# Will this change to a Trainium2 kernel pass its check?

The kernel runs 3 model parts in a row (aimv2, helium, llama1b) on the 8 cores of one Trainium2 chip. It is written with Tile and Bass and kept as a source tree under src/, which a build step joins into one file. The check builds it, runs it in the instruction-level simulator with the race detector on, and compares the outputs with a reference. The source before the change passes.

## The change

~~~diff
--- a/src/common/stream.py
+++ b/src/common/stream.py
@@ -1,5 +1,5 @@
-RING = 12
-WINDOW = 4
+RING = 8
+WINDOW = 3
 class Stream:
     def __init__(self, tc):
         self.tc, self.nc = tc, tc.nc
--- a/src/helium/loads.py
+++ b/src/helium/loads.py
@@ -6,12 +6,12 @@
     w, first = ((b.wqkv, 0), (b.wtwin, 1024))[half]
     for c, n, name in ((0, HEADS * P, "helium_w_q"), (HEADS * P, P, "helium_w_k"), (HEADS * P + P, P, "helium_w_v")):
         src = ins[name][first : first + 1024, :].rearrange("(k p) c -> p k c", p=P)
-        loads += pieces(w, w[:, :, c : c + n], src, 1024 // n)
+        loads.append((w, w[:, :, c : c + n], src))
     if half:
         for raw, name in ((b.cosn, "helium_cos"), (b.sinn, "helium_sin")):
             loads.append((raw, raw[:], ins[name][:, :].rearrange("(t p) c -> p t c", p=P)))
     k.stream.load("load_helium", loads, after=after)
 def load_back(k, b, after):
     src = k.ins["helium_w_o"][:, :].rearrange("(k p) c -> p k c", p=P)
-    k.stream.load("load_helium_o", pieces(b.wo, b.wo[:], src, 4), after=after)
+    k.stream.load("load_helium_o", pieces(b.wo, b.wo[:], src, 8), after=after)
 
--- a/src/llama1b/loads.py
+++ b/src/llama1b/loads.py
@@ -4,17 +4,17 @@
 def load_cache(k, c, which, after):
     tensor, name = {"k": (c.kc, "llama1b_k_past"), "v": (c.vc, "llama1b_v_past")}[which]
     src = k.ins[name][:, 0, :, :].rearrange("b (p t) e -> p b t e", p=P)
-    k.stream.load("load_cache", pieces(tensor, tensor[:], src, 4), after=after)
+    k.stream.load("load_cache", pieces(tensor, tensor[:], src, 8), after=after)
 def load_front(k, c, after):
     ins, loads = k.ins, []
     for first, n, name in ((0, HEADS * HEAD, "q"), (HEADS * HEAD, HEAD, "k"), ((HEADS + 1) * HEAD, HEAD, "v")):
         src = ins[f"llama1b_w_{name}"][:, :].rearrange("(k p) c -> p k c", p=P)
         for w, tiles in ((c.wqkv[0], slice(0, FIRST)), (c.wqkv[1], slice(FIRST, KT))):
-            loads += pieces(w, w[:, :, first : first + n], src[:, tiles, :], 1280 // n)
+            loads.append((w, w[:, :, first : first + n], src[:, tiles, :]))
     for raw, name in ((c.cosn, "cos"), (c.sinn, "sin")):
         loads.append((raw, raw[:], ins[f"llama1b_{name}"][0:1, :].to_broadcast([SEQS, 32])))
     k.stream.load("load_llama1b", loads, after=after)
 def load_back(k, c, after):
     src = k.ins["llama1b_w_o"][:, :].rearrange("(k p) c -> p k c", p=P)
-    k.stream.load("load_llama1b_o", pieces(c.wo, c.wo[:], src, 4), after=after)
+    k.stream.load("load_llama1b_o", pieces(c.wo, c.wo[:], src, 8), after=after)
 
~~~

## Review

The diff lowers RING from 12 to 8 and WINDOW from 4 to 3 in src/common/stream.py, and regroups loads handed to the stream. From that hunk: how do RING and WINDOW enter the choice of semaphores, the waits and the order of the streamed loads?

~~~text
$ cat -n src/common/stream.py | sed -n '1,60p'
1	RING = 12
2	WINDOW = 4
3	class Stream:
4	    def __init__(self, tc):
5	        self.tc, self.nc = tc, tc.nc
6	        self.ring = [tc.alloc_semaphore(f"load{i}") for i in range(RING)]
7	        self.total = [0] * RING
8	        self.next = 0
9	    def load(self, name, loads, queue="sync", after=()):
10	        done, count, engine, window = {}, {}, getattr(self.nc, queue), WINDOW if after else 0
11	        with self.tc.tile_critical(name=name, done=done):
12	            if after:
13	                engine.keepalive_nop([engine.lower_ap(t[:]) for t in after])
14	                done[self.ring[self.next % RING], 16] = [t[:] for t in after]
15	            listed = {(self.next + j) % RING for j in range(len(loads))}
16	            for tensor, dst, src in loads:
17	                i, behind = self.next % RING, (self.next - window) % RING
18	                if window:
19	                    engine.wait_ge(self.ring[behind], count.get(behind, 0 if behind in listed else self.total[behind]))
20	                self.next += 1
21	                count[i] = count.get(i, 0) + 16
22	                self.total[i] += 16
23	                engine.dma_start(dst, src).then_inc(self.ring[i], 16)
24	                done.setdefault((self.ring[i], count[i]), []).append(tensor[:])
25	def pieces(tensor, dst, src, step):
26	    n = dst.shape[1]
27	    return [(tensor, dst[:, i : min(i + step, n)], src[:, i : min(i + step, n)]) for i in range(0, n, step)]
~~~

A load takes ring slots in turn; with after it waits on the slot WINDOW back, without after line 10 sets window to 0 and line 18 skips that wait. Possible hazards: two unordered loads sharing one semaphore when a windowless list exceeds 8, and a cross-list reuse. From lines 9-19: which callers pass no after, and with which lists?

~~~text
$ grep -rnE 'stream\.load\(|pieces\(|Stream\(|RING|WINDOW|load_front\(|load_back\(|load_cache\(|load_half\(|stream\.(ring|total|next)' src
src/aimv2/loads.py:13:    k.stream.load("load_gains", first, queue="scalar")
src/aimv2/loads.py:14:    k.stream.load("load_entry", rows + projections)
src/aimv2/loads.py:20:    k.stream.load("load_mlp", [
src/common/core.py:12:        self.stream = Stream(tc)
src/common/stream.py:1:RING = 12
src/common/stream.py:2:WINDOW = 4
src/common/stream.py:6:        self.ring = [tc.alloc_semaphore(f"load{i}") for i in range(RING)]
src/common/stream.py:7:        self.total = [0] * RING
src/common/stream.py:10:        done, count, engine, window = {}, {}, getattr(self.nc, queue), WINDOW if after else 0
src/common/stream.py:14:                done[self.ring[self.next % RING], 16] = [t[:] for t in after]
src/common/stream.py:15:            listed = {(self.next + j) % RING for j in range(len(loads))}
src/common/stream.py:17:                i, behind = self.next % RING, (self.next - window) % RING
src/common/stream.py:25:def pieces(tensor, dst, src, step):
src/llama1b/loads.py:4:def load_cache(k, c, which, after):
src/llama1b/loads.py:7:    k.stream.load("load_cache", pieces(tensor, tensor[:], src, 4), after=after)
src/llama1b/loads.py:8:def load_front(k, c, after):
src/llama1b/loads.py:13:            loads += pieces(w, w[:, :, first : first + n], src[:, tiles, :], 1280 // n)
src/llama1b/loads.py:16:    k.stream.load("load_llama1b", loads, after=after)
src/llama1b/loads.py:17:def load_back(k, c, after):
src/llama1b/loads.py:19:    k.stream.load("load_llama1b_o", pieces(c.wo, c.wo[:], src, 4), after=after)
src/helium/loads.py:4:def load_front(k, b, half, after):
src/helium/loads.py:9:        loads += pieces(w, w[:, :, c : c + n], src, 1024 // n)
src/helium/loads.py:13:    k.stream.load("load_helium", loads, after=after)
src/helium/loads.py:14:def load_back(k, b, after):
src/helium/loads.py:16:    k.stream.load("load_helium_o", pieces(b.wo, b.wo[:], src, 4), after=after)
~~~

Lines 13, 14 and 20 of src/aimv2/loads.py call the stream with no after on their lines; line 13 puts load_gains on the scalar queue while line 14 uses the default sync queue. These loads are likely windowless. How long is each list, and into which tiles does each entry write?

~~~text
$ cat -n src/aimv2/loads.py | sed -n '1,40p'
1	from src.aimv2.config import TILES
2	from src.common import gains
3	from src.common.types import P, ds
4	def load_entry(k, p):
5	    ins, x = k.ins, k.ins["aimv2_x"]
6	    rows = [(p.x[t], p.x[t][:], x[t * P : (t + 1) * P, :]) for t in range(TILES)]
7	    first = gains.loads(k, k.gains.first, gains.FIRST)
8	    projections = []
9	    for part, w in enumerate((p.w1a, p.w1b)):
10	        for i, name in enumerate(("aimv2_w_q", "aimv2_w_k", "aimv2_w_v")):
11	            src = ins[name][part * 512 : part * 512 + 512, :].rearrange("(k p) c -> p k c", p=P)
12	            projections.append((w, w[:, :, i, :], src))
13	    k.stream.load("load_gains", first, queue="scalar")
14	    k.stream.load("load_entry", rows + projections)
15	def load_rest(k, p):
16	    ins = k.ins
17	    own = ins["aimv2_x"][:, ds(k.pid * P, P)].rearrange("(t p) c -> p t c", p=P)
18	    k.nc.gpsimd.dma_start(p.xs[:], own)
19	    down = ins["aimv2_w_down"]
20	    k.stream.load("load_mlp", [
21	        (p.wo, p.wo[:], ins["aimv2_w_o"][:, :].rearrange("(k p) c -> p k c", p=P)),
22	        (p.wg, p.wg[:], ins["aimv2_w_gate"][:, :].rearrange("(k p) c -> p k c", p=P)),
23	        (p.wu, p.wu[:], ins["aimv2_w_up"][:, :].rearrange("(k p) c -> p k c", p=P)),
24	        (p.wd, p.wd[:, 0:2, :], down[0 : 2 * P, :].rearrange("(k p) c -> p k c", p=P)),
25	        (p.wd, p.wd[0:96, 2, :], down[2 * P :, :]),
26	        *gains.loads(k, k.gains.second, gains.SECOND),
27	    ])
~~~

load_gains runs on scalar and load_entry on sync, both windowless; load_entry has TILES rows plus 6 projections, load_mlp has 5 entries of 4 weights plus gains.SECOND. From those names: what are TILES, FIRST and SECOND?

~~~text
$ grep -rnE 'TILES\b.*=|FIRST\b|SECOND\b|def loads|load_entry\(|load_rest\(|\.load_front|\.load_back|\.load_cache|return \[\(|KT\b.*=|load_(front|back|cache|entry|rest)\b' src
src/aimv2/config.py:2:TILES = TOKENS // 128
src/aimv2/config.py:4:KT = WIDTH // 128
src/aimv2/project.py:8:    matmul.accumulate(nc, out, [(p.wo[:, i, :], p.mixR[t][:, i, :]) for i in range(KT)], stop=False)
src/aimv2/loads.py:4:def load_entry(k, p):
src/aimv2/loads.py:7:    first = gains.loads(k, k.gains.first, gains.FIRST)
src/aimv2/loads.py:14:    k.stream.load("load_entry", rows + projections)
src/aimv2/loads.py:15:def load_rest(k, p):
src/aimv2/loads.py:26:        *gains.loads(k, k.gains.second, gains.SECOND),
src/aimv2/qkv.py:25:                                    start=i == 0 and t == 0, stop=i == KT - 1 and t == TILES - 1)
src/schedule.py:47:        (a_loads.load_entry, a),
src/schedule.py:57:        (a_loads.load_rest, a),
src/schedule.py:58:        (h_loads.load_front, b, 0, []),
src/schedule.py:81:        (sq, a, t1, k.dve), (h_loads.load_front, b, 1, [a.sq[1]]), (h_loads.load_back, b, [a.sq[1]]),
src/schedule.py:93:        return [(h_norm.tables, b, t), (h_qkv.swap, b, t), (h_qkv.values, b, t), (h_qkv.rotate, b, t), (h_project.own_columns, a, b, t)]
src/schedule.py:95:        return [(h_att.mix, b, t, 0), (h_att.mix, b, t, 1), (h_att.send, b, t)]
src/schedule.py:97:        return [(h_norm.squares, a, b, t), (h_qkv.products, a, b, t, 0), (h_norm.sums, b, t), (h_norm.roots, b, t),
src/schedule.py:102:        *front(0)[:1], (l_loads.load_cache, c, "k", [b.sq[0]]), (l_loads.load_front, c, [b.sq[0]]), (l_loads.load_cache, c, "v", [b.sq[0]]),
src/schedule.py:109:        (l_enter.gain, c), (l_loads.load_back, c, [c.xg]), (l_qkv.products, c, 0), (l_enter.sums, c), (l_enter.roots, c), (l_qkv.products, c, 1),
src/common/gains.py:3:FIRST = (("aimv2_g_a", 8), ("aimv2_g_m", 8))
src/common/gains.py:4:SECOND = (("helium_g_a", 16), ("llama1b_g_a", 16))
src/common/gains.py:9:def loads(k, raw, inputs):
src/common/stream.py:27:    return [(tensor, dst[:, i : min(i + step, n)], src[:, i : min(i + step, n)]) for i in range(0, n, step)]
src/common/matmul.py:15:    return [(j * P, P) for j in range(n)]
src/llama1b/mix.py:10:    past = wide(bank)[:, 0 : TILES * ROWS].rearrange("p (t c) -> p t c", t=TILES)
src/llama1b/config.py:2:KT = 16
src/llama1b/config.py:3:FIRST = 10
src/llama1b/config.py:4:TILES = PAST // 128
src/llama1b/project.py:7:    matmul.accumulate(nc, out, [(c.mixR[:, i // 2, i % 2, :], c.wo[:, i, :]) for i in range(KT)], stop=False)
src/llama1b/plan.py:4:from src.llama1b.config import COLUMNS, FIRST, HEAD, HEADS, KT, OUT, PAIRS, PAST, ROWS, SEQS, TILES
src/llama1b/plan.py:10:FRONT_A = {"wqkv0": ([P, FIRST, COLUMNS], BF16)}
src/llama1b/plan.py:11:FRONT_B = {"wqkv1": ([P, KT - FIRST, COLUMNS], BF16)}
src/llama1b/plan.py:51:        return self.wqkv[0][:, i, :] if i < FIRST else self.wqkv[1][:, i - FIRST, :]
src/llama1b/cache.py:22:    return [(turn, c, 2 * i, BANKS[i % 2], *(act, dve)[i % 2]) for i in range(4)]
src/llama1b/loads.py:3:from src.llama1b.config import FIRST, HEAD, HEADS, KT, SEQS
src/llama1b/loads.py:4:def load_cache(k, c, which, after):
src/llama1b/loads.py:7:    k.stream.load("load_cache", pieces(tensor, tensor[:], src, 4), after=after)
src/llama1b/loads.py:8:def load_front(k, c, after):
src/llama1b/loads.py:12:        for w, tiles in ((c.wqkv[0], slice(0, FIRST)), (c.wqkv[1], slice(FIRST, KT))):
src/llama1b/loads.py:17:def load_back(k, c, after):
src/helium/config.py:2:TILES = TOKENS // 128
(45 lines in all)
~~~

The order between load_gains on scalar and load_entry on sync depends on what tile_critical does with done and its semaphores, called on line 11 of src/common/stream.py. Where in the library is tile_critical defined?

~~~text
$ grep -rnE 'tile_critical|\bdone\b' lib/concourse
(library or docs, not printed)
~~~

The first grep put FIRST and SECOND at two entries each (src/common/gains.py lines 3 and 4), and TILES as TOKENS // 128 without TOKENS. The second pointed to lib/concourse/tile_rust.pyi line 849, a declaration with done. Reading there: what does tile_critical guarantee for done counts and a semaphore shared by two criticals?

~~~text
$ cat -n lib/concourse/tile_rust.pyi | sed -n '846,915p'
(library or docs, not printed)
~~~

The stub at lines 849-855 of tile_rust.pyi gives only the signature, so those lines did not show what done guarantees. Still open: slot sharing between load_gains on scalar, load_entry and load_mlp. What do the docs say about done, and about semaphore counts carried from one critical to another?

~~~text
$ grep -rnE 'done=|`done`|done\[|critical.*(semaphore|count)|(semaphore|count).*critical' docs
(library or docs, not printed)
~~~

The grep pointed to 02-tile.md lines 118-160: counts in done run from a section's entry, so sections may share a semaphore. This did not say who orders two sections on one semaphore. Reading there: does Tile make a section wait until a shared semaphore's earlier increments landed, and how are wait values handled?

~~~text
$ cat -n docs/trainium-docs/programming-models/02-tile.md | sed -n '116,166p'
(library or docs, not printed)
~~~

Lines 147-157 showed that values in done count from section entry and that this core's increment of a listed semaphore waits for the previous section's complete count, so slot reuse across sections is ordered by Tile; between the instructions of one body Tile adds no waits (line 118). The hazard left is a windowless section longer than 8 entries. From TILES in src/aimv2/config.py: what is TOKENS, and which entry counts does it fix?

~~~text
$ grep -rnE '^(TOKENS|HEADS|HEAD|SEQS|PAST|WIDTH|OUT|P)\b.*=|return \[.*raw|p\.x\[|p\.w1[ab]' src
src/aimv2/norm.py:8:        inst = norms.square_rows(nc, p.h[t][:], mean, p.x[t][:], WIDTH)
src/aimv2/norm.py:10:        inst = norms.square_rows_with_eps(nc, p.h[t][:], mean, p.x[t][:], WIDTH, EPS)
src/aimv2/norm.py:12:    lane.over(p.x[t], p.h[t], p.ssq[i])
src/aimv2/norm.py:27:        p.at["scaled", t] = k.dve.add(norms.scale_rows(k.nc, k.nc.vector, p.h[t][:], p.x[t][:], r))
src/aimv2/norm.py:28:        k.dve.over(p.x[t], p.h[t], p.r[first // 2])
src/aimv2/config.py:1:TOKENS, WIDTH, HEAD, HIDDEN = 512, 1024, 128, 352
src/aimv2/plan.py:20:HEADS = {
src/aimv2/loads.py:6:    rows = [(p.x[t], p.x[t][:], x[t * P : (t + 1) * P, :]) for t in range(TILES)]
src/aimv2/loads.py:9:    for part, w in enumerate((p.w1a, p.w1b)):
src/aimv2/qkv.py:6:        tensor = (p.w1a, p.w1b)[i // 4]
src/aimv2/qkv.py:18:        w = (p.w1a, p.w1b)[i // 4][:, i % 4, :, :]
src/aimv2/qkv.py:27:    pe.over(p.w1a, p.w1b, p.hT, q, kk, v)
src/common/types.py:8:P = 128
src/llama1b/config.py:1:SEQS, WIDTH, HEAD, HEADS, PAST = 16, 2048, 64, 4, 512
src/llama1b/config.py:8:OUT = 256
src/helium/config.py:1:TOKENS, HEAD, HEADS = 384, 128, 2
src/helium/config.py:4:OUT = 256
~~~

TOKENS 512 over 128 gives TILES 4, so load_entry has 4 rows plus 6 projections, 10 entries; entries 8 and 9 (w_k, w_v of p.w1b) take the slots of entries 0 and 1 (p.x[0], p.x[1]) when RING is 8. Printed lines 8 and 10 of src/aimv2/norm.py read p.x. Around those: who reads p.x[0] and p.x[1], and does anything there wait ahead?

~~~text
$ cat -n src/aimv2/norm.py | sed -n '1,32p'
1	from src.aimv2.config import EPS, KT, WIDTH
2	from src.common import matmul, norms
3	from src.common.arena import wide
4	from src.common.types import P
5	def squares(k, p, t, lane):
6	    nc, i, mean = k.nc, t // 2, p.ssq[t // 2][:, t % 2 : t % 2 + 1]
7	    if lane is k.act:
8	        inst = norms.square_rows(nc, p.h[t][:], mean, p.x[t][:], WIDTH)
9	    else:
10	        inst = norms.square_rows_with_eps(nc, p.h[t][:], mean, p.x[t][:], WIDTH, EPS)
11	    p.at["squared", t] = lane.add(inst)
12	    lane.over(p.x[t], p.h[t], p.ssq[i])
13	def roots(k, p, first, without_eps):
14	    mean, r = p.ssq[first // 2], p.r[first // 2]
15	    for t in without_eps:
16	        column = mean[:, t % 2 : t % 2 + 1]
17	        k.dve.wait(p.at["squared", t])
18	        n = k.dve.add(norms.add_eps(k.nc.vector, column, column, EPS))
19	    k.dve.over(mean)
20	    k.pool.wait(n, p.at["squared", first], p.at["squared", first + 1])
21	    p.at["rooted", first] = k.pool.add(norms.inverse_root(k, r[:], mean[:]))
22	    k.pool.over(mean, r)
23	def scale(k, p, first):
24	    k.dve.wait(p.at["rooted", first])
25	    for j, t in enumerate((first, first + 1)):
26	        r = p.r[first // 2][:, j : j + 1]
27	        p.at["scaled", t] = k.dve.add(norms.scale_rows(k.nc, k.nc.vector, p.h[t][:], p.x[t][:], r))
28	        k.dve.over(p.x[t], p.h[t], p.r[first // 2])
29	def turn(k, p, t):
30	    bank = k.bank[t]
31	    out = wide(bank)[:].rearrange("p (k c) -> p k c", k=KT)
32	    k.pe.wait(p.at["scaled", t])
~~~

Lines 8 and 10 of src/aimv2/norm.py read p.x[t] with no kernel wait printed ahead, so Tile's wait for the done value 16 of stream.py line 24 stands alone there. Line 166 of 02-tile.md opens the kernel's duties. Reading there: must each listed value be reachable by one set of increments, and does Tile check two DMAs on one slot?

~~~text
$ cat -n docs/trainium-docs/programming-models/02-tile.md | sed -n '166,192p'
(library or docs, not printed)
~~~

Duties 1 and 2 on lines 168-169 ask for true values and for waits among a body's own instructions, and name no check of shared slots. Open: whether the in-order sync queue makes entry 0 finish before entry 8, so that 16 is unambiguous. From the semaphore of stream.py line 23: what do the docs say on several DMAs raising one semaphore?

~~~text
$ grep -rnE 'semaphore race|[Ss]emaphore.*(unordered|two DMAs|several DMAs|out of order|same queue)|DMAs?.*(complete|finish|land).*(order)|(same|one) semaphore.*DMA|DMAs.*(share|same|one) (a )?semaphore' docs
(library or docs, not printed)
~~~

The grep answered: 05-dma-engines.md lines 147 and 152 say a DMA's increments come separately from up to 16 engines, so with two DMAs in flight on one semaphore a wait can pass before the first landed. That leaves the 10-entry windowless load_entry exposed at RING 8. Does the check report it as a semaphore race?

## Verdict

1. The change lowers RING from 12 to 8 and WINDOW from 4 to 3, and merges weight pieces in helium and llama1b.
2. Across sections, src/common/stream.py lists its semaphores in done. Values in done count from section entry, and this core's increment of a listed semaphore waits for the full count of the section before it (02-tile.md lines 147 and 157), so slots shared by load_gains and load_entry are ordered.
3. Inside a windowed section, lines 18-19 make each issue after the first WINDOW wait for the entry WINDOW back. By the ninth entry at distance 3, the entry 8 back has been waited for, so slot reuse is ordered. The number of pieces per llama1b cache load was not read.
4. The waits of a window's first entries use total for a slot outside the list and 0 for a slot of the list (line 19). Their scheduling order was not read, so a hang there stays open but is weighed as unlikely.
5. load_entry (src/aimv2/loads.py line 14) passes no after, so window is 0. TOKENS 512 over 128 gives 4 rows, plus 2 * 3 projections: 10 entries. With 12 slots each had its own semaphore. With 8, entries 8 and 9 (w_k and w_v of p.w1b) share slots with p.x[0] and p.x[1], and no wait separates them.
6. src/aimv2/norm.py lines 8 and 10 read p.x[t] with no other wait printed there; value 16 can be met by mixed increments of both DMAs (05-dma-engines.md lines 147 and 152). This risk weighs most: likely a semaphore race.

Forecast: semaphore race.

## The check

~~~text
tile_stack_aimv2_helium_llama1b.py: 44 modules, 1505 lines
E   concourse.bass_interp.WorkerRaceCondition: Worker process crashed during simulation: 1 (exit code 1), 2 (exit code 1), 3 (exit code 1), 4 (exit code 1), 5 (exit code 1), 6 (exit code 1), 7 (exit code 1), 8 (exit code 1)
E   Worker 1 raised bass_rust.SemaphoreRace: SP (I-347) increments semaphore 107:load2 from 16 to 32 and is not ordered after Activation (I-383)'s wait for it >= 16, which can be met by SP (I-339) (incremented it to 16) and also by this update: on hardware the wait may pass after either.
E   (The other workers' errors are in this exception's `raised`, and on stderr.)
1 failed
~~~

## Finding the cause

The run answered yes: SP's increment of load2 from 16 to 32 is unordered with Activation's wait for 16, and load2 is the slot that load_entry's first entry takes if load_gains takes two. A fix can order that increment or give the entry a slot of its own. Does the library say whether the increment must follow the first increment, or the wait itself?

~~~text
$ grep -rnE 'SemaphoreRace|can be met by|semaphore race|met by' lib/concourse
(library or docs, not printed)
~~~

The grep pointed to lib/concourse/race_detector.pyi line 42, a declaration of SemaphoreRace, and did not show the rule. Reading there: does its text say that an increment ordered after the completed earlier increment is accepted, even if it is not ordered after the wait?

~~~text
$ cat -n lib/concourse/race_detector.pyi | sed -n '1,60p'
(library or docs, not printed)
~~~

The earlier grep gave src/common/gains.py line 9 as the loads helper, whose entry count decides which slot load_entry starts on and how long load_mlp is. How many entries do FIRST and SECOND each make, and can load_mlp exceed 8?

~~~text
$ cat -n src/common/gains.py | sed -n '1,22p'
1	from src.common.arena import wide
2	from src.common.types import BF16, P
3	FIRST = (("aimv2_g_a", 8), ("aimv2_g_m", 8))
4	SECOND = (("helium_g_a", 16), ("llama1b_g_a", 16))
5	class Gains:
6	    def __init__(self, arena_, at, end):
7	        self.first, at = arena_.place("gain_rows1", [16, P], BF16, at, end)
8	        self.second, self.end = arena_.place("gain_rows2", [32, P], BF16, at, end)
9	def loads(k, raw, inputs):
10	    out, row = [], 0
11	    for name, n in inputs:
12	        out.append((raw, raw[row : row + n, :], k.ins[name][:].rearrange("(k p) -> k p", p=P)))
13	        row += n
14	    return out
15	def turn(k, number, which):
16	    nc, bank, columns = k.nc, k.bank[number], getattr(k.consts, f"gains{which}")
17	    raw = (k.gains.first, k.gains.second)[which - 1]
18	    rows = raw.shape[0]
19	    k.take(k.pe, number)
20	    n = k.pe.add(nc.tensor.transpose(wide(bank)[:, 0:rows], raw[:], k.consts.ident[0:rows, 0:rows]))
21	    k.pe.over(raw)
22	    k.dve.wait(n)
~~~

The stub's lines 41-42 did not show the detector's rule; src/common/gains.py lines 9-14 gave one entry per name, so two for FIRST and two for SECOND, making load_mlp 5 + 2 = 7 entries, within 8. load_entry begins at slot 2. Does a wait before a windowless slot is raised again satisfy the detector?

SP raises load2 from 16 to 32 (I-347) with nothing ordering that after Activation's wait for 16, which SP's I-339 also meets. load_gains takes slots 0 and 1 (two entries, src/common/gains.py lines 3 and 9-14). load_entry, at src/aimv2/loads.py line 14, then takes 4 rows plus 6 projections from slot 2 on, so p.x[0] likely holds load2 at 16 and entry 8, w_k of p.w1b, raises it to 32. It passes no after, so line 10 of src/common/stream.py sets window to 0 and line 18 issues no wait. Lowering RING from 12 to 8 set this off: 10 entries fitted 12 slots, but two now share slots with earlier entries.

~~~diff
--- a/src/common/stream.py
+++ b/src/common/stream.py
@@ -17,6 +17,8 @@
                 i, behind = self.next % RING, (self.next - window) % RING
                 if window:
                     engine.wait_ge(self.ring[behind], count.get(behind, 0 if behind in listed else self.total[behind]))
+                elif i in count:
+                    engine.wait_ge(self.ring[i], count[i])
                 self.next += 1
                 count[i] = count.get(i, 0) + 16
                 self.total[i] += 16
~~~

The check likely passes: in a windowless list the issuing engine now waits for a slot's earlier load before raising that slot again, so each count is met by one load. RING 8, WINDOW 3 and the merged pieces stay as changed.

~~~text
tile_stack_aimv2_helium_llama1b.py: 44 modules, 1507 lines
Relative error of output 0 in the simulator: 4.038e-03
Relative error of output 1 in the simulator: 6.257e-03
Relative error of output 2 in the simulator: 7.531e-03
1 passed
~~~

## Why

In src/common/stream.py a load list without after gets window 0, so the test on line 18 skips the wait. The load_entry list in src/aimv2/loads.py has 4 rows and 6 projections. With RING cut from 12 to 8, its last two entries, w_k and w_v of p.w1b, reuse the slots of p.x[0] and p.x[1]. The failed run reports SemaphoreRace on load2: SP's increment from 16 to 32 is not ordered after Activation's wait for 16. With RING still 8, a wait for a repeated slot's earlier count made the check pass. The runs do not separate the two reused slots, and matching load2 to p.x[0] rests on counting entries.

Here the check failed where load_entry repeated slots without a wait, and held where each of its entries had its own slot or a repeat waited for the earlier count.

Read before the verdict: src/common/stream.py:1-60, src/aimv2/loads.py:1-40, lib/concourse/tile_rust.pyi:846-915, docs/trainium-docs/programming-models/02-tile.md:116-166, src/aimv2/norm.py:1-32, docs/trainium-docs/programming-models/02-tile.md:166-192.
